# Will this change to a Trainium2 kernel pass its check?

The kernel runs 3 model parts in a row (tinystar, lstm, stablelm) on the 8 cores of one Trainium2 chip. It is written with Tile and Bass and kept as a source tree under src/, which a build step joins into one file. The check builds it, runs it in the instruction-level simulator with the race detector on, and compares the outputs with a reference. The source before the change passes.

## The change

~~~diff
--- a/src/duet.py
+++ b/src/duet.py
@@ -46,11 +46,10 @@
         project.first_rows(s, self.arena, self.c, self.ls, 6)
     def statistics(self, s):
         heads.statistics(s, self.sl)
+    def own_columns(self, s):
         load.own_input(s, self.c, self.sl, self.own)
     def turned(self, s):
         heads.turned(s, self.arena, self.c, self.sl)
-    def scaled(self, s):
-        heads.scaled(s, s.act, self.arena, self.sl, 1)
     def qkv(self, part):
         return lambda s: heads.project(s, self.arena, self.c, self.sl, part)
     def rotate(self, s):
@@ -70,13 +69,13 @@
     def pieces(self):
         low, high = (0, 1), (2, 3)
         return (
-            (self.second_drive, self.by_step(2), self.by_step(3), self.own_inputs(0), self.turn(2), self.late(3), self.drive(1, low), self.warm(2),
-             self.turn(2)),
+            (self.second_drive, self.by_step(2), self.by_step(3), self.own_inputs(0), self.turn(2), self.late(3), self.drive(1, low), self.turn(2)),
             (self.drive(1, high), self.by_step(4), self.by_step(5), self.own_inputs(1), self.columns, self.late(3), self.drive(2, low)),
-            (self.product(0), self.first_rows, self.turn(3), self.late(3), self.turned_rows(0), self.drive(2, high), self.turn(1), self.warm(2)),
-            (self.statistics, self.by_step(6), self.by_step(7), self.late(3), self.own_inputs(2), self.drive(3, low)),
-            (self.drive(3, high), self.scaled, self.turn(4), self.late(3), self.own_inputs(3), self.qkv(0)),
-            (self.turn(4), self.late(4), self.qkv(1), self.rotate, self.qkv(2)),
+            (self.product(0), self.drive(2, (2,)), self.first_rows, self.turn(3), self.late(3), self.drive(2, (3,)), self.turned_rows(0),
+             self.turn(3)),
+            (self.statistics, self.by_step(6), self.by_step(7), self.late(3), self.own_inputs(2), self.drive(3, (0, 1, 2))),
+            (self.drive(3, (3,)), self.turn(4), self.late(3), self.own_inputs(3), self.own_columns, self.qkv(0), self.turn(2)),
+            (self.turn(4), self.late(4), self.qkv(1), self.rotate),
             (self.product(1), self.queries, self.decode.prepare, self.late(4), self.turn(4), self.scores(0), self.turned_rows(1),
              self.scores(1), self.rows(0)),
             (self.late(5), self.product(2), self.rows(1), self.exp, self.turn(4), self.scores(2), self.weigh(0), self.weigh(1),
@@ -107,7 +106,6 @@
                 norm.power(lanes, c, sl, self.exchange.cc.last_trigger)
                 with Section(lanes, "centre") as s:
                     self.turned(s)
-                    self.turn(4)(s)
         self.mix()
         for half in range(2):
             self.exchange.gather(sl.mixall[half][:].rearrange("p r u b -> p r (u b)"), sl.mixt[half][:].rearrange("p u b -> p (u b)"))
@@ -134,10 +132,11 @@
             d.mix(s, 1)
             d.take(s, 0)
             d.take(s, 1)
+            self.qkv(2)(s)
+            self.turned_rows(3)(s)
             d.finish(s, 0)
-            self.turned_rows(3)(s)
+            d.spread(s, 3)
             d.mix(s, 2)
-            d.spread(s, 3)
             d.mix(s, 3)
             d.new_weights(s, 1)
             d.take(s, 2)
--- a/src/stablelm/heads.py
+++ b/src/stablelm/heads.py
@@ -12,9 +12,9 @@
     s.done(s.dve, p.mv, p.rstd, p.xn, p.x)
     for h in range(2):
         n = norm.turn(s, c, 6 + h, arena.bank16(6 + h), [p.xn[:, k * P:(k + 1) * P] for k in range(4 * h, 4 * h + 4)], ready[h])
-        if h == 0:
-            s.dve.wait(s.pe, n)
-            scaled(s, s.dve, arena, p, 0)
+        lane = (s.dve, s.act)[h]
+        lane.wait(s.pe, n)
+        scaled(s, lane, arena, p, h)
     s.done(s.pe, p.xn, c.ident, arena.pairs[3])
 def scaled(s, lane, arena, p, h):
     ps = arena.bank16(6 + h)
@@ -22,17 +22,13 @@
         i = k % 4
         norm.scale(s, lane, p.ht[:, k, :], ps[:, i * P:(i + 1) * P], p.vec[:, k:k + 1], p.vec[:, KT + k:KT + k + 1])
     s.give(6 + h, lane)
-    s.give("ht", lane)
     s.done(lane, p.ht, p.vec, arena.pairs[3])
 def project(s, arena, c, p, n):
     nc = s.lanes.nc
     bank, cols = 6 + n % 2, slice(n * OWN, (n + 1) * OWN)
     s.claim(s.pe, bank)
     ps = arena.bank(bank)[:, 0:OWN]
-    order = (*range(4), *range(8, 12), *range(4, 8), *range(12, 16))
-    for k in order:
-        if k == 4:
-            s.claim(s.pe, "ht")
+    for k in range(KT):
         nc.tensor.matmul(ps, lhsT=p.ht[:, k, :], rhs=p.w[n][:, k, :], start=k == 0, stop=False)
     k = s.pe.mark(nc.tensor.matmul(ps, lhsT=c.ones[:, 0:P], rhs=p.bias[:, cols], start=False, stop=True))
     s.give(p.w[n].name, s.pe, k)
~~~

## Review

The change moves the second scaling into heads.turned, drops the ht claim and reorders pieces in src/duet.py. What does src/duet.py hold around those pieces before the change?

~~~text
$ cat -n src/duet.py | sed -n '1,80p'
1	from src.common import norm
2	from src.common.order import Section
3	from src.common.types import Act
4	from src.common.warm import warm
5	from src.lstm import cell, project, start, steps
6	from src.lstm.config import EARLY
7	from src.stablelm import attend, heads, load, output
8	class Duet:
9	    def __init__(self, lanes, arena, c, ls, sl, keys, stream, exchange, ins, vectors):
10	        self.lanes, self.arena, self.c, self.ls, self.sl, self.stream, self.exchange = lanes, arena, c, ls, sl, stream, exchange
11	        self.keys, self.decode = keys, attend.Decode(lanes.nc, arena, c, sl)
12	        self.own, self.vectors, self.ins = lanes.dma(), vectors, ins
13	    def turn(self, n):
14	        return lambda s: self.keys.turn(s, n)
15	    def pump(self, n):
16	        return lambda s: self.stream.pump(s, n)
17	    def late(self, n):
18	        def piece(s):
19	            s.sp.wait(s.dve, s.dve.n)
20	            self.stream.pump(s, n)
21	        return piece
22	    def drive(self, i, quarters, step=(0, 1)):
23	        return lambda s: cell.drive(s, self.arena, self.c, self.ls, i, quarters, step)
24	    def second_drive(self, s):
25	        s.pe.wait(s.dve, s.dve.n)
26	        self.drive(0, range(4), (1,))(s)
27	    def columns(self, s):
28	        load.columns(s, self.arena, self.c, self.sl, 4)
29	    def warm(self, n):
30	        def piece(s):
31	            warm(s, self.arena, 5, self.c.ident[:], self.ls.w_back[:, 0, :], n)
32	            s.done(s.pe, self.c.ident)
33	        return piece
34	    def by_step(self, n):
35	        return lambda s: s.give(("inputs", n // 2), s.dve, cell.by_step(s, s.dve, self.ls, n // 2, n % 2))
36	    def own_inputs(self, i):
37	        def piece(s):
38	            s.sp.wait(s.dve, s.dve.n)
39	            project.own_columns(s, self.c, self.ls, i, self.own)
40	        return piece
41	    def product(self, i):
42	        return lambda s: project.product(s, self.arena, self.c, self.ls, i, 7)
43	    def turned_rows(self, i):
44	        return lambda s: project.turned(s, self.arena, self.c, self.ls, i, 7)
45	    def first_rows(self, s):
46	        project.first_rows(s, self.arena, self.c, self.ls, 6)
47	    def statistics(self, s):
48	        heads.statistics(s, self.sl)
49	        load.own_input(s, self.c, self.sl, self.own)
50	    def turned(self, s):
51	        heads.turned(s, self.arena, self.c, self.sl)
52	    def scaled(self, s):
53	        heads.scaled(s, s.act, self.arena, self.sl, 1)
54	    def qkv(self, part):
55	        return lambda s: heads.project(s, self.arena, self.c, self.sl, part)
56	    def rotate(self, s):
57	        heads.rotate(s, self.sl)
58	    def queries(self, s):
59	        heads.spread(s, self.arena, self.c, self.sl, self.decode)
60	    def scores(self, g):
61	        return lambda s: self.decode.scores(s, g)
62	    def rows(self, *groups):
63	        return lambda s: self.decode.rows(s, *groups)
64	    def exp(self, s):
65	        self.c.table(s, Act.Exp)
66	    def weigh(self, g):
67	        return lambda s: self.decode.weigh(s, g)
68	    def spread(self, g):
69	        return lambda s: self.decode.spread(s, g)
70	    def pieces(self):
71	        low, high = (0, 1), (2, 3)
72	        return (
73	            (self.second_drive, self.by_step(2), self.by_step(3), self.own_inputs(0), self.turn(2), self.late(3), self.drive(1, low), self.warm(2),
74	             self.turn(2)),
75	            (self.drive(1, high), self.by_step(4), self.by_step(5), self.own_inputs(1), self.columns, self.late(3), self.drive(2, low)),
76	            (self.product(0), self.first_rows, self.turn(3), self.late(3), self.turned_rows(0), self.drive(2, high), self.turn(1), self.warm(2)),
77	            (self.statistics, self.by_step(6), self.by_step(7), self.late(3), self.own_inputs(2), self.drive(3, low)),
78	            (self.drive(3, high), self.scaled, self.turn(4), self.late(3), self.own_inputs(3), self.qkv(0)),
79	            (self.turn(4), self.late(4), self.qkv(1), self.rotate, self.qkv(2)),
80	            (self.product(1), self.queries, self.decode.prepare, self.late(4), self.turn(4), self.scores(0), self.turned_rows(1),
~~~

Lines 1 to 80 of src/duet.py show that pieces returns tuples of callables that take an argument s, and that statistics also loaded own_input through self.own. How does the rest of src/duet.py order these pieces, the exchange and the final part?

~~~text
$ cat -n src/duet.py | sed -n '80,159p'
80	            (self.product(1), self.queries, self.decode.prepare, self.late(4), self.turn(4), self.scores(0), self.turned_rows(1),
81	             self.scores(1), self.rows(0)),
82	            (self.late(5), self.product(2), self.rows(1), self.exp, self.turn(4), self.scores(2), self.weigh(0), self.weigh(1),
83	             self.turned_rows(2), self.scores(3), self.rows(2, 3), self.spread(0), self.spread(1)),
84	        )
85	    def sends(self):
86	        ls, sl, gather = self.ls, self.sl, self.exchange.gather
87	        inputs = lambda n: lambda: start.send_inputs(ls, self.exchange, n)
88	        rows = lambda i: lambda: self.outputs.rows(self.exchange, ls, i)
89	        tokens = lambda: self.outputs.tokens(self.exchange, ls)
90	        return ((inputs(4), inputs(5)), (inputs(6),), (lambda: gather(sl.x[:], ls.first[:]), inputs(7)), (), (rows(0),), (), (rows(1),),
91	                (rows(2), tokens))
92	    def run(self, outputs):
93	        self.outputs = outputs
94	        lanes, arena, c, ls, sl = self.lanes, self.arena, self.c, self.ls, self.sl
95	        for n in range(EARLY):
96	            start.send_inputs(ls, self.exchange, n, hold=n == 1)
97	        with Section(lanes, "start_state") as s:
98	            start.start_state(s, arena, c, ls)
99	            c.table(s, Act.Sigmoid)
100	            load.small(s, self.ins, sl, self.vectors)
101	            s.sp.wait(s.act, s.act.n)
102	            self.stream.pump(s, 2)
103	            self.keys.turn(s, 4)
104	        for n, (pieces, sends) in enumerate(zip(self.pieces(), self.sends())):
105	            steps.run(lanes, arena, c, ls, n, self.exchange, pieces, sends)
106	            if n == 3:
107	                norm.power(lanes, c, sl, self.exchange.cc.last_trigger)
108	                with Section(lanes, "centre") as s:
109	                    self.turned(s)
110	                    self.turn(4)(s)
111	        self.mix()
112	        for half in range(2):
113	            self.exchange.gather(sl.mixall[half][:].rearrange("p r u b -> p r (u b)"), sl.mixt[half][:].rearrange("p u b -> p (u b)"))
114	        outputs.rows(self.exchange, ls, 3)
115	        outputs.store_tokens()
116	        for i in range(4):
117	            outputs.store_rows(i)
118	        for half in range(2):
119	            output.run(lanes, arena, sl, half)
120	            rows = slice(half * 64, half * 64 + 64)
121	            self.exchange.to_first(sl.y2all[half][rows], sl.y2[rows], lambda r: sl.y2all[half][rows, r, :])
122	        for half in range(2):
123	            outputs.store_last(sl.y2all[half], half)
124	    def mix(self):
125	        d = self.decode
126	        with Section(self.lanes, "mix") as s:
127	            self.stream.pump(s, len(self.stream.loads) - self.stream.sent)
128	            d.weigh(s, 2)
129	            d.weigh(s, 3)
130	            self.product(3)(s)
131	            d.mix(s, 0)
132	            d.new_weights(s, 0)
133	            d.spread(s, 2)
134	            d.mix(s, 1)
135	            d.take(s, 0)
136	            d.take(s, 1)
137	            d.finish(s, 0)
138	            self.turned_rows(3)(s)
139	            d.mix(s, 2)
140	            d.spread(s, 3)
141	            d.mix(s, 3)
142	            d.new_weights(s, 1)
143	            d.take(s, 2)
144	            d.take(s, 3)
145	            d.finish(s, 1)
~~~

The first eighty lines of src/duet.py gave the pieces, with own_inputs and own_input both using the DMA lane self.own. What do the functions in src/stablelm/heads.py touch: claims, gives, waits and done marks for ht, the banks and the weights?

~~~text
$ cat -n src/stablelm/heads.py | sed -n '1,80p'
1	from src.common import moves, norm
2	from src.common.types import P, Alu, Axis
3	from src.stablelm.config import BATCH, E, EPS, GROUPS, HEADS, KT, OWN, PER, ROT
4	def halves(p):
5	    x = p.x[:].rearrange("b r n -> b (r n)")
6	    return [x[:, h * 512:(h + 1) * 512] for h in range(2)]
7	def statistics(s, p):
8	    norm.stats(s, halves(p), p, EPS)
9	    s.done(s.dve, p.x)
10	def turned(s, arena, c, p):
11	    ready = [norm.centre(s, p.xn[:, h * 512:(h + 1) * 512], x, p) for h, x in enumerate(halves(p))]
12	    s.done(s.dve, p.mv, p.rstd, p.xn, p.x)
13	    for h in range(2):
14	        n = norm.turn(s, c, 6 + h, arena.bank16(6 + h), [p.xn[:, k * P:(k + 1) * P] for k in range(4 * h, 4 * h + 4)], ready[h])
15	        if h == 0:
16	            s.dve.wait(s.pe, n)
17	            scaled(s, s.dve, arena, p, 0)
18	    s.done(s.pe, p.xn, c.ident, arena.pairs[3])
19	def scaled(s, lane, arena, p, h):
20	    ps = arena.bank16(6 + h)
21	    for k in (*range(4 * h, 4 * h + 4), *range(8 + 4 * h, 12 + 4 * h)):
22	        i = k % 4
23	        norm.scale(s, lane, p.ht[:, k, :], ps[:, i * P:(i + 1) * P], p.vec[:, k:k + 1], p.vec[:, KT + k:KT + k + 1])
24	    s.give(6 + h, lane)
25	    s.give("ht", lane)
26	    s.done(lane, p.ht, p.vec, arena.pairs[3])
27	def project(s, arena, c, p, n):
28	    nc = s.lanes.nc
29	    bank, cols = 6 + n % 2, slice(n * OWN, (n + 1) * OWN)
30	    s.claim(s.pe, bank)
31	    ps = arena.bank(bank)[:, 0:OWN]
32	    order = (*range(4), *range(8, 12), *range(4, 8), *range(12, 16))
33	    for k in order:
34	        if k == 4:
35	            s.claim(s.pe, "ht")
36	        nc.tensor.matmul(ps, lhsT=p.ht[:, k, :], rhs=p.w[n][:, k, :], start=k == 0, stop=False)
37	    k = s.pe.mark(nc.tensor.matmul(ps, lhsT=c.ones[:, 0:P], rhs=p.bias[:, cols], start=False, stop=True))
38	    s.give(p.w[n].name, s.pe, k)
39	    lane = s.dve if n % 2 else s.act
40	    s.give(bank, lane, moves.copy_after(s, lane, p.qkv[:, cols], ps, (s.pe, k)))
41	    s.hand(s.pe, p.ht)
42	    s.done(s.pe, p.w[n], p.bias, c.ones, arena.pairs[3])
43	    s.done(lane, p.qkv, arena.pairs[3])
44	def rotate(s, p):
45	    nc = s.lanes.nc
46	    x = p.qkv[:, 0:2 * OWN].rearrange("p (h t r) -> p h t r", h=2 * HEADS, r=ROT)[:, :, 0:2, :]
47	    a, b = (p.rot[:, i, :].rearrange("p (h t r) -> p h t r", t=2, r=ROT) for i in range(2))
48	    s.dve.wait_self()
49	    s.dve.mark(nc.vector.tensor_tensor(a, x, p.cs[:, 0:2, :].unsqueeze(1).to_broadcast([P, 2 * HEADS, 2, ROT]), Alu.mult))
50	    for t in range(2):
51	        one = p.cs[:, 2 + t:3 + t, :].to_broadcast([P, 2 * HEADS, ROT])
52	        s.dve.mark(nc.vector.tensor_tensor(b[:, :, t, :], x[:, :, 1 - t, :], one, Alu.mult))
53	    s.dve.wait_self()
54	    n = s.dve.mark(nc.vector.tensor_tensor(x, a, b, Alu.add))
55	    s.dve.wait_self()
56	    q, k = p.qkv[:, 0:OWN], p.qkv[:, OWN:2 * OWN]
57	    s.dve.mark(nc.vector.tensor_tensor(k, q, k, Alu.mult))
58	    s.dve.wait_self()
59	    s.dve.mark(nc.vector.tensor_reduce(p.stat[:, 7, :], k.rearrange("p (h e) -> p h e", e=E), axis=Axis.X, op=Alu.add))
60	    moves.copy_after(s, s.act, p.qd[:], q, (s.dve, n))
61	    s.done(s.dve, p.qkv, p.rot, p.cs, p.stat)
62	    s.done(s.act, p.qkv, p.qd)
63	def regroup(s, p, ps, values, out, picks, rows=slice(0, P)):
64	    nc, n = s.lanes.nc, rows.stop - rows.start
65	    spread = p.conv[:, picks, 0:n].rearrange("p (c j) -> p c j", j=PER)
66	    cols = n // PER
67	    first = rows.start // PER
68	    wide = values[:, first:first + cols].unsqueeze(2).to_broadcast([P, cols, PER])
69	    k = s.dve.mark(nc.vector.tensor_tensor(spread, wide, p.place[:].unsqueeze(1).to_broadcast([P, cols, PER]), Alu.mult))
70	    s.pe.wait(s.dve, k)
71	    k = s.pe.mark(nc.tensor.matmul(ps[rows, 0:GROUPS], lhsT=p.conv[:, picks, 0:n], rhs=p.quarter[:], start=True, stop=True))
72	    k = moves.copy_after(s, s.dve, out[rows], ps[rows, 0:GROUPS], (s.pe, k))
73	    s.done(s.pe, p.conv, p.quarter)
74	    s.done(s.dve, p.conv, p.place, p.stat)
75	    return k
76	def spread(s, arena, c, p, decode):
77	    cleared = s.dve.mark(s.lanes.nc.vector.memset(p.qx[:], 0.0))
78	    ps = arena.bank16(6)[:, 0:2 * P]
79	    s.claim(s.pe, 6)
80	    n = moves.turn(s, c, ps, [p.qd[:, t::2] for t in range(2)])
~~~

Lines 19 to 42 of src/stablelm/heads.py show that qkv(0) claims bank 6 and formerly claimed ht, while the changed project claims the bank alone. Which files of src/ define Section and the claim, give, hand and done methods?

~~~text
$ grep -rnE 'class |def (claim|give|hand|done|wait|wait_self|mark|dma|power)\b' src
src/duet.py:8:class Duet:
src/outputs.py:4:class Outputs:
src/tinystar/start.py:60:class Arrived:
src/tinystar/plan.py:4:class Plan:
src/tinystar/attend.py:9:class Attend:
src/tinystar/attend.py:16:    def claim(self, *banks):
src/common/norm.py:16:def power(lanes, c, p, send=None):
src/common/arena.py:12:class Region:
src/common/arena.py:23:class Arena:
src/common/stream.py:2:class Load:
src/common/stream.py:8:class Slots:
src/common/stream.py:26:class Stream:
src/common/order.py:1:class Lane:
src/common/order.py:4:    def mark(self, inst, by=1):
src/common/order.py:8:    def wait(self, other, n):
src/common/order.py:12:    def wait_self(self):
src/common/order.py:14:class Lanes:
src/common/order.py:25:    def dma(self):
src/common/order.py:29:class Section:
src/common/order.py:42:    def done(self, lane, *tensors):
src/common/order.py:45:    def hand(self, lane, *tensors, skip=0):
src/common/order.py:49:    def give(self, what, lane, n=None):
src/common/order.py:51:    def claim(self, lane, *what):
src/common/consts.py:4:class Consts:
src/common/exchange.py:5:class Exchange:
src/lstm/plan.py:3:class Plan:
src/build.py:43:class Module:
src/build.py:112:            self.edit(n.lineno, line.index(n.name.encode(), line.index(b"class " if isinstance(n, ast.ClassDef) else b"def ", n.col_offset) + 4), n.name, self.prefix + n.name)
src/stablelm/plan.py:5:class Plan:
src/stablelm/attend.py:6:class Decode:
src/stablelm/keys.py:4:class Keys:
~~~

The definitions of Lane, Lanes and Section are all in src/common/order.py from line 1 to line 51 and beyond. What does each of claim, give, hand and done do, and what does the end of a Section order between engines?

~~~text
$ cat -n src/common/order.py | sed -n '1,80p'
1	class Lane:
2	    def __init__(self, engine, sem):
3	        self.engine, self.sem, self.n, self.seen = engine, sem, 0, {}
4	    def mark(self, inst, by=1):
5	        inst.then_inc(self.sem, by)
6	        self.n += by
7	        return self.n
8	    def wait(self, other, n):
9	        if n > self.seen.get(other, 0):
10	            self.engine.wait_ge(other.sem, n)
11	            self.seen[other] = n
12	    def wait_self(self):
13	        self.wait(self, self.n)
14	class Lanes:
15	    def __init__(self, tc, dmas):
16	        nc = tc.nc
17	        self.tc, self.nc = tc, nc
18	        self.spare = [tc.alloc_semaphore(f"dma{i}") for i in range(dmas)]
19	        self.pe = Lane(nc.tensor, tc.alloc_semaphore("lane_pe"))
20	        self.act = Lane(nc.scalar, tc.alloc_semaphore("lane_act"))
21	        self.dve = Lane(nc.vector, tc.alloc_semaphore("lane_dve"))
22	        self.pool = Lane(nc.gpsimd, tc.alloc_semaphore("lane_pool"))
23	        self.sp = Lane(nc.sync, None)
24	        self.dmas = []
25	    def dma(self):
26	        lane = Lane(None, self.spare.pop(0))
27	        self.dmas.append(lane)
28	        return lane
29	class Section:
30	    def __init__(self, lanes, name):
31	        self.lanes, self.name, self.keys, self.credits, self.arrivals = lanes, name, {}, {}, {}
32	        self.ends, self.hands, self.banks = {}, [], {}
33	        self.pe, self.act, self.dve, self.pool, self.sp = lanes.pe, lanes.act, lanes.dve, lanes.pool, lanes.sp
34	    def _all(self):
35	        return [self.pe, self.act, self.dve, self.pool, self.sp, *self.lanes.dmas]
36	    def __enter__(self):
37	        for lane in self._all():
38	            lane.n, lane.seen = 0, {}
39	        self.guard = self.lanes.tc.tile_critical(name=self.name, done=self.keys)
40	        self.guard.__enter__()
41	        return self
42	    def done(self, lane, *tensors):
43	        self.banks.update({(lane, t.name): (lane.n, t) for t in tensors if t.name.startswith("banks")})
44	        self.ends.setdefault(lane, {}).update((t.name, t) for t in tensors if not t.name.startswith("banks"))
45	    def hand(self, lane, *tensors, skip=0):
46	        self.hands.append((lane, lane.n + skip, tensors))
47	    def early(self, lane, *tensors):
48	        lane.engine.clobber_nop([lane.engine.lower_ap(t[:]) for t in tensors])
49	    def give(self, what, lane, n=None):
50	        self.credits.setdefault(what, []).append((lane, lane.n if n is None else n))
51	    def claim(self, lane, *what):
52	        for one in what:
53	            for other, n in self.credits.pop(one, ()):
54	                lane.wait(other, n)
55	    def arrived(self, lane, tensor):
56	        for dma, n in self.arrivals.get(tensor.name, ()):
57	            lane.wait(dma, n)
58	    def load(self, lane, out, in_, *tensors, engine=None, run=None):
59	        cap = {"max_dma_last_dim": run} if run else {}
60	        n = lane.mark((engine or self.lanes.nc.sync).dma_start(out=out, in_=in_, **cap), 16)
61	        if tensors:
62	            self.done(lane, *tensors)
63	        return n
64	    def __exit__(self, *args):
65	        if args[0] is None:
66	            for (lane, _), (n, bank) in self.banks.items():
67	                self.keys.setdefault((lane.sem, n), []).append(bank[:])
68	            for lane, n, tensors in self.hands:
69	                self.keys.setdefault((lane.sem, min(n, lane.n)), []).extend(t[:] for t in tensors)
70	            for lane in self._all():
71	                if lane.n:
72	                    self.keys.setdefault((lane.sem, lane.n), []).extend(t[:] for t in self.ends.get(lane, {}).values())
73	        return self.guard.__exit__(*args)
~~~

src/common/order.py shows that credits live inside one Section, that lane counts restart at each Section, and that the end hands Tile a list of tensors by semaphore count. Which tensors lie where, according to src/stablelm/plan.py?

~~~text
$ cat -n src/stablelm/plan.py | sed -n '1,80p'
1	from src.common.types import BF16, F32, P
2	from src.stablelm.config import BATCH, CHUNK, GROUPS, HALF, HEADS, KT, OWN, PER, ROT, RUN
3	KB = 1024
4	VALUES = (("ring", 18 * KB), ("ring", 27 * KB), ("ring", 36 * KB), ("ring", 45 * KB), ("raw", 0), ("ring", 0), ("keys", 0), ("keys", 8 * KB))
5	class Plan:
6	    def __init__(self, arena):
7	        const = arena.region("const", skip=14 * KB + 512)
8	        self.rows = const.take("sl_rows", [2 * KT, P], BF16)
9	        self.vec = const.take("sl_vec", [P, 2 * KT], F32)
10	        self.bias = const.take("sl_bias", [1, 3 * OWN], BF16)
11	        self.cs16 = const.take("sl_cs16", [P, 4, ROT], BF16)
12	        self.cs = const.take("sl_cs", [P, 4, ROT], F32)
13	        self.stack = const.take("sl_stack", [P, OWN // HEADS], BF16)
14	        self.place = const.take("sl_place", [P, PER], F32)
15	        self.quarter = const.take("sl_quarter", [P, GROUPS], F32)
16	        self.w = [arena.region("ring", skip=skip * KB).take(f"sl_w{n}", [P, KT, OWN], BF16) for n, skip in (("q", 0), ("k", 9), ("v", 54))]
17	        self.w_o = arena.region("ring", skip=9 * KB).take("sl_w_o", [P, KT, OWN], BF16)
18	        keys = arena.region("keys")
19	        self.keys = [keys.take(f"sl_k{i}", [P, CHUNK, P, 2], BF16) for i in range(BATCH // CHUNK)]
20	        keys = arena.region("keys", skip=P)
21	        self.raw = [keys.take(f"sl_raw{i}", [P, CHUNK, RUN], BF16) for i in range(BATCH // CHUNK)]
22	        places = [(name, skip + at) for name, skip in VALUES for at in (0, 4 * KB)]
23	        self.values = [arena.region(name, skip=skip).take(f"sl_v{i}", [P, CHUNK, RUN], BF16) for i, (name, skip) in enumerate(places)]
24	        early = arena.region("act")
25	        self.x = early.take("sl_x", [P, 8, P], BF16)
26	        self.xown = early.take("sl_xown", [P, OWN], BF16)
27	        self.st = early.take("sl_st", [P, 2, 6], F32)
28	        self.mv = early.take("sl_mv", [P, 2], F32)
29	        self.rstd = early.take("sl_rstd", [P, 1], F32)
30	        self.stat = early.take("sl_stat", [P, 8, GROUPS], F32)
31	        early = arena.region("act", skip=3 * KB)
32	        self.qkv = early.take("sl_qkv", [P, 3 * OWN], F32)
33	        self.rot = early.take("sl_rot", [P, 2, 8 * 2 * ROT], F32)
34	        self.qd = early.take("sl_qd", [P, OWN], BF16)
35	        self.qx = early.take("sl_qx", [P, 2, HEADS, BATCH], BF16)
36	        late = arena.region("act", skip=8 * KB)
37	        self.y2all = [late.take(f"sl_y2all{i}", [P, 8, OWN], BF16) for i in range(2)]
38	        self.xn = arena.region("act", skip=43904).take("sl_xn", [P, HALF], BF16)
39	        dead = arena.region("const", skip=2 * KB)
40	        self.scores = dead.take("sl_scores", [P, GROUPS, P], F32)
41	        self.back = dead.take("sl_back", [P, GROUPS, P], BF16)
42	        self.weights = dead.take("sl_weights", [P, GROUPS, P], BF16)
43	        self.px = [dead.take(f"sl_px{g}", [P, 2, 8, PER], BF16) for g in range(GROUPS)]
44	        self.conv = dead.take("sl_conv", [P, 2, P], F32)
45	        assert dead.at <= arena.region("const", skip=11 * KB).at
46	        self.ht = arena.region("act", skip=26112).take("sl_ht", [P, KT, P], BF16)
47	        late = arena.region("act", skip=26112)
48	        self.m1 = late.take("sl_m1", [P, HEADS, P], BF16)
49	        self.mix32 = late.take("sl_mix32", [P, OWN], F32)
50	        self.mixb = late.take("sl_mixb", [P, OWN], BF16)
51	        self.mixt = [late.take(f"sl_mixt{i}", [P, 2, P // 2], BF16) for i in range(2)]
52	        self.y2 = late.take("sl_y2", [P, OWN], BF16)
53	        late = arena.region("act", skip=30 * KB)
54	        self.mixall = [late.take(f"sl_mixall{i}", [P, 8, 2, P // 2], BF16) for i in range(2)]
~~~

src/stablelm/plan.py lines 46 to 52 put ht at 26112 of act, where m1 also starts and mix32, mixb, mixt and y2 follow behind it, and qkv(2) would now read ht inside the mix Section. Which of those tiles does src/stablelm/attend.py write before qkv(2)?

~~~text
$ cat -n src/stablelm/attend.py | sed -n '1,80p'
1	from src.common import moves
2	from src.common.types import P, Act, Alu, Axis
3	from src.stablelm.config import CHUNK, E, HEADS, OWN, PARTS, PER, SCALE
4	from src.stablelm.heads import regroup
5	SCORES, MIX = (4, 5, 0, 1), (2, 3, 4, 5)
6	class Decode:
7	    def __init__(self, nc, arena, c, p):
8	        self.nc, self.arena, self.c, self.p = nc, arena, c, p
9	        self.counts = {}
10	    def note(self, s, lane, *key):
11	        self.counts.setdefault((s, *key), []).append((lane, lane.n))
12	    def follow(self, s, lane, *key):
13	        for other, n in self.counts.get((s, *key), ()):
14	            lane.wait(other, n)
15	    def prepare(self, s):
16	        for px in self.p.px:
17	            s.dve.mark(self.nc.vector.memset(px[:], 0.0))
18	        self.note(s, s.dve, "cleared")
19	        s.done(s.dve, *self.p.px)
20	    def scores(self, s, g):
21	        nc, p, bank = self.nc, self.p, SCORES[g]
22	        s.claim(s.pe, bank)
23	        ps = self.arena.bank(bank)[:, 0:P].rearrange("p (h b) -> p h b", b=PER)
24	        for keys in p.keys[PARTS * g:PARTS * (g + 1)]:
25	            s.claim(s.pe, ("turned", keys.name))
26	        self.follow(s, s.pe, "queries")
27	        for b in range(g * PER, (g + 1) * PER):
28	            keys = p.keys[b // CHUNK]
29	            for t in range(2):
30	                last = nc.tensor.matmul(ps[:, :, b % PER], lhsT=keys[:, b % CHUNK, :, t], rhs=p.qx[:, t, :, b], start=b % PER + t == 0,
31	                                        stop=b % PER + t == PER, skip_group_check=True)
32	        s.pe.mark(last)
33	        self.note(s, s.pe, "scored", g)
34	        for keys in p.keys[PARTS * g:PARTS * (g + 1)]:
35	            s.give(keys.name, s.pe)
36	        s.done(s.pe, p.qx, self.arena.pairs[bank // 2], *p.keys[PARTS * g:PARTS * (g + 1)])
37	    def turned_scores(self, g):
38	        return self.arena.bank(SCORES[g])[:, P:2 * P]
39	    def rows(self, s, *groups):
40	        p, counts = self.p, []
41	        for g in groups:
42	            self.follow(s, s.act, "scored", g)
43	            counts.append(moves.copy(s, s.act, p.scores[:, g, :], self.arena.bank(SCORES[g])[:, 0:P]))
44	            s.done(s.act, p.scores, self.arena.pairs[SCORES[g] // 2])
45	        for g, n in zip(groups, counts):
46	            s.pe.wait(s.act, n)
47	            s.pe.mark(self.nc.tensor.transpose(self.turned_scores(g), p.scores[:, g, :], self.c.ident32[:]))
48	            self.note(s, s.pe, "rows", g)
49	            s.done(s.pe, p.scores, self.arena.pairs[SCORES[g] // 2], self.c.ident32)
50	    def weigh(self, s, g):
51	        nc, p, pair = self.nc, self.p, self.arena.pairs[SCORES[g] // 2]
52	        col = lambda i: p.stat[:, i, g:g + 1]
53	        self.follow(s, s.dve, "rows", g)
54	        s.dve.mark(nc.vector.reduce_max(col(1), self.turned_scores(g), axis=Axis.X))
55	        s.dve.wait_self()
56	        n = s.dve.mark(nc.vector.tensor_scalar(col(1), col(1), col(0), -SCALE, Alu.max, Alu.mult))
57	        s.act.wait(s.dve, n)
58	        s.act.mark(nc.scalar.activation(p.weights[:, g, :], self.turned_scores(g), Act.Exp, bias=col(1), scale=SCALE, accum_out=col(3)))
59	        s.act.mark(nc.scalar.activation(col(2), col(0), Act.Exp, bias=col(1), scale=SCALE))
60	        s.give(SCORES[g], s.act)
61	        self.note(s, s.act, "weighed", g)
62	        s.done(s.dve, p.stat, pair)
63	        s.done(s.act, p.stat, p.weights, pair)
64	    def spread(self, s, g):
65	        nc, p = self.nc, self.p
66	        col = lambda i: p.stat[:, i, g:g + 1]
67	        self.follow(s, s.dve, "weighed", g)
68	        s.dve.mark(nc.vector.tensor_tensor(col(4), col(3), col(2), Alu.add))
69	        s.dve.wait_self()
70	        s.dve.mark(nc.vector.reciprocal(col(4), col(4)))
71	        s.dve.wait_self()
72	        s.dve.mark(nc.vector.tensor_scalar(p.weights[:, g, :], p.weights[:, g, :], col(4), None, Alu.mult))
73	        s.dve.mark(nc.vector.tensor_tensor(col(5), col(2), col(4), Alu.mult))
74	        s.dve.wait_self()
75	        s.dve.mark(nc.vector.transpose(p.back[:, g, :], p.weights[:, g, :]))
76	        s.dve.wait_self()
77	        src = p.back[:, g, :].rearrange("p (r s b) -> p r s b", r=2, s=2)
78	        out = p.px[g][:].rearrange("p r (h s) b -> p h r s b", s=2)
79	        s.act.wait(s.dve, s.dve.n)
80	        self.follow(s, s.act, "cleared")
~~~

Hazards open so far: ht bytes shared with m1 and its neighbours, the dropped ht claim, and own_input moved. What do the later lines of src/stablelm/attend.py do in take, new_weights, finish and mix?

~~~text
$ cat -n src/stablelm/attend.py | sed -n '81,150p'
81	        for h in range(HEADS):
82	            rows = slice(h * PER, (h + 1) * PER)
83	            moves.copy(s, s.dve if h < 2 else s.act, out[rows, h], src[rows])
84	        for lane in (s.act, s.dve):
85	            self.note(s, lane, "spread", g)
86	            s.done(lane, p.stat, p.weights, p.back, p.px[g])
87	    def mix(self, s, g):
88	        nc, p, bank = self.nc, self.p, MIX[g]
89	        s.claim(s.pe, bank)
90	        self.follow(s, s.pe, "spread", g)
91	        ps = self.arena.bank(bank)[:, 0:8 * PER]
92	        for b in range(g * PER, (g + 1) * PER):
93	            values, at = p.values[b // CHUNK], b % PER * 8
94	            s.arrived(s.pe, values)
95	            for pair in range(2):
96	                last = nc.tensor.matmul(ps[:, at:at + 8], lhsT=values[:, b % CHUNK, pair * P:(pair + 1) * P], rhs=p.px[g][:, pair, :, b % PER],
97	                                        start=at == 0 and pair == 0, stop=b % PER == PER - 1 and pair == 1, skip_group_check=True)
98	        s.pe.mark(last)
99	        self.note(s, s.pe, "mixed", g)
100	        s.done(s.pe, p.px[g], self.arena.pairs[bank // 2], *p.values[PARTS * g:PARTS * (g + 1)])
101	    def take(self, s, g):
102	        p, pair = self.p, self.arena.pairs[MIX[g] // 2]
103	        src = self.arena.bank(MIX[g])[:, 0:8 * PER].rearrange("p (b h s) -> p s h b", h=HEADS, s=2)
104	        for t, lane in enumerate((s.act, s.dve)):
105	            rows = slice(t * E, (t + 1) * E)
106	            self.follow(s, lane, "mixed", g)
107	            moves.copy(s, lane, p.m1[rows, :, g * PER:(g + 1) * PER], src[rows, t])
108	            self.note(s, lane, "taken", g)
109	            s.give(MIX[g], lane)
110	            s.done(lane, p.m1, pair)
111	    def new_weights(self, s, half):
112	        rows = slice(half * 64, half * 64 + 64)
113	        for g in (2 * half, 2 * half + 1):
114	            self.follow(s, s.dve, "spread", g)
115	        s.dve.wait_self()
116	        s.claim(s.pe, 6)
117	        s.give(6, s.dve, regroup(s, self.p, self.arena.bank(6), self.p.stat[:, 5, :], self.p.stat[:, 6, :], half, rows))
118	    def finish(self, s, half):
119	        nc, p = self.nc, self.p
120	        rows = slice(half * 64, half * 64 + 64)
121	        for g in (2 * half, 2 * half + 1):
122	            self.follow(s, s.pe, "taken", g)
123	        s.claim(s.pe, half)
124	        ps = self.arena.bank(half)[rows, 0:OWN]
125	        for h in range(HEADS):
126	            last = nc.tensor.matmul(ps[:, h * E:(h + 1) * E], lhsT=p.m1[:, h, rows], rhs=p.stack[:], start=h == 0, stop=h == 3, skip_group_check=True)
127	        n = s.pe.mark(last)
128	        heads = lambda t: t.rearrange("p (h e) -> p h e", e=E)
129	        new = heads(p.qkv[rows, 2 * OWN:])
130	        s.dve.wait_self()
131	        s.dve.mark(nc.vector.tensor_tensor(heads(p.mix32[rows, :]), new, p.stat[rows, 6, :].unsqueeze(2).to_broadcast([64, HEADS, E]), Alu.mult))
132	        s.dve.wait_self()
133	        s.dve.wait(s.pe, n)
134	        n = s.dve.mark(nc.vector.tensor_tensor(p.mixb[rows, :], p.mix32[rows, :], ps, Alu.add))
135	        s.claim(s.pe, 7)
136	        s.pe.wait(s.dve, n)
137	        out = self.arena.bank16(7)[:, 0:P]
138	        n = moves.turn(s, self.c, out, [p.mixb[rows, u * P:(u + 1) * P] for u in range(2)], rows)
139	        s.give(7, s.dve, moves.copy_after(s, s.dve, p.mixt[half][:].rearrange("p u b -> p (u b)"), out, (s.pe, n)))
140	        s.done(s.pe, p.m1, p.stack, p.mixb, self.c.ident, self.arena.pairs[0], self.arena.pairs[3])
141	        s.hand(s.dve, p.mixt[half])
142	        s.done(s.dve, p.mix32, p.mixb, p.stat, p.qkv, self.arena.pairs[0], self.arena.pairs[3])
~~~

Lines 101 to 110 of src/stablelm/attend.py show take writing m1 on two engines after mixed, and the diff puts qkv(2), which reads ht, after both takes. Does src/common/arena.py give ht and m1 separate Tile tiles or raw overlapping bytes?

~~~text
$ cat -n src/common/arena.py | sed -n '1,60p'
1	from src.common.types import BF16, F32, P, U8
2	KB = 1024
3	SIZES = {F32: 4, BF16: 2, U8: 1}
4	REGIONS = {
5	    "const": (0, 17 * KB),
6	    "act": (17 * KB, 47616),
7	    "ring": (17 * KB + 47616, 63 * KB),
8	    "raw": (80 * KB + 47616, 16 * KB),
9	    "keys": (96 * KB + 47616, 64 * KB + 128),
10	}
11	END = 160 * KB + 47616 + 128
12	class Region:
13	    def __init__(self, arena, name, start, size):
14	        self.arena, self.name, self.at, self.end = arena, name, start, start + size
15	    def take(self, name, shape, dtype):
16	        size = SIZES[dtype]
17	        for n in shape[1:]:
18	            size *= n
19	        at = self.at
20	        self.at += -(-size // 32) * 32
21	        assert self.at <= self.end, f"{name} ends {self.at - self.end} bytes behind region {self.name}"
22	        return self.arena.place(name, shape, dtype, at)
23	class Arena:
24	    def __init__(self, nc):
25	        self.nc = nc
26	        self.base = -(-nc.sbuf_base // 32) * 32
27	        self.slab = nc.alloc_sbuf_tensor("arena", [P, END + 32], U8)
28	        self.pairs = [nc.alloc_psum_tensor(f"banks{2 * i}{2 * i + 1}", [P, 1024], F32) for i in range(4)]
29	    def place(self, name, shape, dtype, at):
30	        return self.nc.alloc_sbuf_tensor_at(name, list(shape), dtype, offset=self.base + at)
31	    def region(self, name, skip=0):
32	        start, size = REGIONS[name]
33	        return Region(self, name, start + skip, size - skip)
34	    def bank(self, i, n=1):
35	        first = i % 2 * 512
36	        return self.pairs[i // 2][:, first:first + 512 * n]
37	    def bank16(self, i, n=1):
38	        return self.bank(i, n).bitcast(BF16)
~~~

The mapping of overlaps by Section is decided in the library behind tile_critical, which src/common/order.py calls with done keys. What do the pages in docs say of tile_critical, of done=, and of tensors that share bytes at fixed offsets?

~~~text
$ grep -rnE 'done=|tile_critical|alloc_sbuf_tensor_at' docs
(library or docs, not printed)
~~~

The grep in docs pointed to trainium-docs/programming-models/02-tile.md lines 118 to 160, which say a section body is raw Bass and that, with done=, Tile treats tensors which alloc_sbuf_tensor_at placed on shared bytes under different names as aliases, whose accesses it orders in the code around the bodies and where a body begins or ends. What do the items on aliases inside one body and on left-out tensors say?

~~~text
$ cat -n docs/trainium-docs/programming-models/02-tile.md | sed -n '147,172p'
(library or docs, not printed)
~~~

The lines in 02-tile.md leave the order among the instructions of one body to the kernel, so ht against m1 in mix rests on the code. Take writes m1 after mixed, and the change puts qkv(2) into the same body, so no section edge lies between that write and the read of ht; turned_rows(3) stands between qkv(2) and finish. Does src/lstm/project.py make either engine wait there?

~~~text
$ cat -n src/lstm/project.py | sed -n '1,70p'
1	import concourse.bass as bass
2	from src.common import moves
3	from src.common.types import P, Alu
4	from src.lstm.config import FT, KT, SEQS
5	def own_columns(s, c, p, i, lane):
6	    src = p.xs[i][:, :, bass.ds(c.pid % FT, 1), :].rearrange("p t f b -> p t (f b)")
7	    s.load(lane, p.xown[:, 2 * i:2 * i + 2, :], src, p.xown, p.xs[i])
8	def product(s, arena, c, p, i, bank):
9	    nc = s.lanes.nc
10	    ps = arena.bank(bank)[:, 0:2 * SEQS]
11	    s.claim(s.pe, bank)
12	    for k in range(KT):
13	        last = nc.tensor.matmul(ps, lhsT=p.w_own[:, k, :], rhs=p.state[i][:, :, k, :], start=k == 0, stop=k == KT - 1)
14	    s.dve.wait(s.pe, s.pe.mark(last))
15	    n = s.dve.mark(nc.vector.scalar_tensor_tensor(p.yt[:].rearrange("p t b -> p (t b)"), ps, p.b_own[:, 0:1],
16	                                                  p.xown[:, 2 * i:2 * i + 2, :].rearrange("p t b -> p (t b)"), Alu.add, Alu.add))
17	    s.give(bank, s.dve)
18	    s.give("yt", s.dve, n)
19	    s.done(s.pe, p.w_own, p.state[i], arena.pairs[bank // 2])
20	    s.done(s.dve, p.yt, p.b_own, p.xown, arena.pairs[bank // 2])
21	def turned(s, arena, c, p, i, bank):
22	    ps = arena.bank16(bank)[0:SEQS, 0:2 * P]
23	    s.claim(s.pe, bank, "yt")
24	    n = moves.turn(s, c, ps, [p.yt[:, t, :] for t in range(2)])
25	    s.give(bank, s.act, moves.copy_after(s, s.act, p.y1[i][:].rearrange("p t u -> p (t u)"), ps, (s.pe, n)))
26	    s.done(s.pe, p.yt, c.ident, arena.pairs[bank // 2])
27	    s.hand(s.act, p.y1[i])
28	    s.done(s.act, arena.pairs[bank // 2])
29	def first_rows(s, arena, c, p, bank):
30	    ps = arena.bank16(bank)[:, 0:P]
31	    s.claim(s.pe, bank, "yt")
32	    n = moves.turn(s, c, ps, [p.yt[:].rearrange("p t b -> p (t b)")[:, 0:P]])
33	    s.give(bank, s.dve, moves.copy_after(s, s.dve, p.first[:], ps, (s.pe, n)))
34	    s.done(s.pe, p.yt)
35	    s.hand(s.dve, p.first)
~~~

No wait on those lines orders take with the read of ht by qkv(2) in mix. Which outcome does the check print?

## Verdict

1. The change moves qkv(2) from step 5 into mix, after take(0) and take(1), and drops the ht claim.
2. src/stablelm/plan.py lines 46 to 48 place ht and m1 both at 26112 of act. Before, ht was last read in step 5 and m1 first written in mix, so the section edges ordered them as aliases. 02-tile.md leaves the order among the instructions of one body to the kernel.
3. take (src/stablelm/attend.py lines 101 to 110) lets the scalar and vector lanes write m1 after "mixed". The tensor engine in qkv(2) claims bank 6 alone, whose credit comes from the earlier new_weights copy. Nothing orders those writes with the matmuls that read ht[:, 0:4]. This likely fires.
4. finish (lines 129 to 133) reads the v columns of qkv on the vector lane. Ahead of that read, finish makes it wait for itself alone; its wait for the tensor engine, on line 133, comes after the read, and neither is a wait for the scalar lane's copy of qkv(2). turned_rows(3) adds no vector wait. This is a second unordered pair.
5. The ht claim in step 4: centre lists ht as done on both lanes, so the section edge covers it.
6. own_input's neighbours in act remain open. A data race is the likelier outcome.

Forecast: data race.

## The check

~~~text
tile_stack_tinystar_lstm_stablelm.py: 35 modules, 1617 lines
E   concourse.bass_interp.WorkerRaceCondition: Worker process crashed during simulation: 2 (exit code 1), 3 (exit code 1), 4 (exit code 1), 5 (exit code 1), 6 (exit code 1), 7 (exit code 1), 8 (exit code 1)
E   Worker 2 raised bass_rust.RaceCondition: Single-core race (core 1)
E   WRITE(timed_kernel/sl_m1_262) without proper synchronization with prior op READ(timed_kernel/sl_ht_261) which is PE instruction #1858, but this WRITE is only synchronized with PE instructions through #1793.
E   Prior Instruction I-4173 :  PE Matmult wait:S[dma0]>=160 out=[dt.float32@banks67_set:[[1024, 128], [1, 256]]] in=[dt.bfloat16@timed_kernel/sl_wv_190_set:[[4096, 128], [1, 256]], dt.bfloat16@timed_kernel/sl_ht_261_set:[[2048, 128], [1, 128]]] start_tensor_calc=True stop_tensor_calc=False tile_size=(128, 128) tile_position=(0, 0)  layer=timed_kernel
E   Current Instruction I-4167 : DVE TensorCopy wait:S[DMAHOSTGEN3_88]>=80 out=[dt.bfloat16@timed_kernel/sl_m1_262_set+32768:[[512, 64], [128, 4], [1, 32]]] in=[dt.float32@banks23_set+65537:[[1024, 64], [2, 4], [8, 32]]]  update:S[lane_dve]++1 layer=timed_kernel
E   Prior READ AP: PhysicalAccessPattern(ap=[[2048, 128], [1, 128]], offset=0, dtype=dt.bfloat16, dynamic_ap_info=None, memref='timed_kernel/sl_ht_261', memsetref='timed_kernel/sl_ht_261_set', shape_register=None, bass_ap=None)
E   Current WRITE AP: PhysicalAccessPattern(ap=[[512, 64], [128, 4], [1, 32]], offset=32768, dtype=dt.bfloat16, dynamic_ap_info=None, memref='timed_kernel/sl_m1_262', memsetref='timed_kernel/sl_m1_262_set', shape_register=None, bass_ap=None)
E   Shadow view of prior READ:1395
E   Shadow view of current WRITE:2616
E   Prior Instruction Traceback:
E     File "test_sim_stack_tinystar_lstm_stablelm.py", line 1161, in test_tile_stack_tinystar_lstm_stablelm
E       _rtest()
E     File "test_sim_stack_tinystar_lstm_stablelm.py", line 867, in test_tile_stack_tinystar_lstm_stablelm
E       _ret = tile_stack_tinystar_lstm_stablelm_kernel(tc, ins, outs)
E     File "src/main.py:9, in tile_stack_tinystar_lstm_stablelm_kernel
E       schedule__run(tc, ins, outs)
E     File "src/schedule.py:47, in schedule__run
E       duet__Duet(lanes, arena, c, ls, sl, keys, stream, exchange, ins, vectors).run(outputs)
E     File "src/duet.py:109, in run
E       self.mix()
E     File "src/duet.py:135, in mix
E       self.qkv(2)(s)
E     File "src/duet.py:54, in <lambda>
E       return lambda s: stablelm_heads__project(s, self.arena, self.c, self.sl, part)
E     File "src/stablelm/heads.py:32, in stablelm_heads__project
E       nc.tensor.matmul(ps, lhsT=p.ht[:, k, :], rhs=p.w[n][:, k, :], start=k == 0, stop=False)
E   Current Instruction Traceback:
E     File "test_sim_stack_tinystar_lstm_stablelm.py", line 1161, in test_tile_stack_tinystar_lstm_stablelm
E       _rtest()
E     File "test_sim_stack_tinystar_lstm_stablelm.py", line 867, in test_tile_stack_tinystar_lstm_stablelm
E       _ret = tile_stack_tinystar_lstm_stablelm_kernel(tc, ins, outs)
E     File "src/main.py:9, in tile_stack_tinystar_lstm_stablelm_kernel
E       schedule__run(tc, ins, outs)
E     File "src/schedule.py:47, in schedule__run
E       duet__Duet(lanes, arena, c, ls, sl, keys, stream, exchange, ins, vectors).run(outputs)
E     File "src/duet.py:109, in run
E       self.mix()
E     File "src/duet.py:133, in mix
E       d.take(s, 0)
E     File "src/stablelm/attend.py:107, in take
...
E     File "src/common/moves.py:11, in common_moves__copy
E       return lane.mark((nc.scalar.copy if lane is s.act else nc.vector.tensor_copy)(out, in_))
E   caused by RuntimeError: in instruction I-4167: OpDebugInfo(OpDebugInfoData { op_name: None, tensorizer_id: None, filename: Some("tile_stack_tinystar_lstm_stablelm.py"), lineno: Some(259), bass_funcname: Some("common_moves__copy"), kernel_name: Some("test_tile_stack_tinystar_lstm_stablelm:timed_kernel"), 
E   (The other workers' errors are in this exception's `raised`, and on stderr.)
1 failed
~~~

## Finding the cause

The message confirms the unordered pair: take(0) at src/duet.py line 133 writes m1 while qkv(2) at line 135 reads ht. Moving m1 off those bytes needs a free kilobyte. Which tiles of src/lstm/plan.py lie in the ring and act regions?

~~~text
$ cat -n src/lstm/plan.py | sed -n '1,70p'
1	from src.common.types import BF16, F32, P
2	from src.lstm.config import FT, HID, KT, PER, SEQS, STEPS
3	class Plan:
4	    def __init__(self, arena):
5	        early = arena.region("act", skip=3072)
6	        self.xt = [early.take(f"ls_xt{n}", [P, 8, FT * PER], BF16) for n in range(STEPS)]
7	        act = arena.region("act", skip=12 * 1024)
8	        self.state = [act.take(f"ls_state{i}", [P, 2, KT, SEQS], BF16) for i in range(4)]
9	        self.h0t = act.take("ls_h0t", [P, KT, SEQS], BF16)
10	        self.xs = [act.take(f"ls_xs{i}", [P, 2, FT, SEQS], BF16) for i in range(4)]
11	        self.xown = act.take("ls_xown", [P, STEPS, SEQS], BF16)
12	        self.send = [act.take(f"ls_send{i}", [P, SEQS], BF16) for i in range(2)]
13	        self.cell = [act.take(f"ls_cell{i}", [P, SEQS], F32) for i in range(2)]
14	        self.gate = act.take("ls_gate", [P, 4, SEQS], F32)
15	        self.prod = act.take("ls_prod", [P, 2, SEQS], F32)
16	        self.xsend = act.take("ls_xsend", [P, STEPS, FT, PER], BF16)
17	        self.yt = act.take("ls_yt", [P, 2, SEQS], BF16)
18	        self.y1 = [act.take(f"ls_y1{i}", [SEQS, 2, P], BF16) for i in range(4)]
19	        self.y0 = arena.region("act", skip=46080).take("y0", [P, FT * P], BF16)
20	        const = arena.region("const", skip=11 * 1024)
21	        self.w_own = const.take("ls_w_own", [P, KT, P], BF16)
22	        self.b_in = const.take("ls_b_in", [1, 4 * P], BF16)
23	        self.b_own = const.take("ls_b_own", [P, 1], F32)
24	        raw = arena.region("raw")
25	        self.w_in = raw.take("ls_w_in", [P, KT, 4 * P], BF16)
26	        self.w_back = raw.take("ls_w_back", [P, KT, 4 * P], BF16)
27	        self.h0 = [arena.region("ring", skip=(8 + 9 * i) * 1024).take(f"ls_h0{i}", [SEQS, HID // 2], BF16) for i in range(2)]
28	        late = arena.region("ring", skip=62 * 1024)
29	        self.c0 = late.take("ls_c0", [SEQS, P], BF16)
30	        self.b_row = late.take("ls_b_row", [1, P], BF16)
31	        self.first = late.take("ls_first", [P, P], BF16)
~~~

src/lstm/plan.py line 27 puts h0 at 8 and 17 KB of ring, each [96, 512] in bf16, so 1 KB lies there between w_k, w_q and the values. Which other tiles in src/ are placed in ring, and where is m1 read or written?

~~~text
$ grep -rnE '"ring"|\.m1\b|mix32|h0\[|ls\.h0\b|slots' src
src/tinystar/project.py:49:    p.slots.free(s, w)
src/tinystar/project.py:61:        counts = queries(s, arena, p, l, p.slots.take(), tiles)
src/tinystar/plan.py:40:        ring = arena.region("ring")
src/tinystar/plan.py:41:        self.slots = Slots([ring.take(f"ts_w{i}", [P, 6, D], BF16) for i in range(7)])
src/tinystar/ffn.py:39:                p.slots.free(s, weights[t // 6])
src/tinystar/ffn.py:51:        w_o = p.slots.take()
src/tinystar/ffn.py:54:        p.slots.free(s, w_o)
src/tinystar/ffn.py:63:        ups = [p.slots.take() for _ in range(4)]
src/tinystar/ffn.py:68:        downs = [p.slots.take() for _ in range(4)]
src/tinystar/ffn.py:76:        p.slots.free(s, *downs)
src/tinystar/load.py:51:    loads = [p.slots.load(view("tinystar_w_q")), p.slots.halves(w_o[0], w_o[1])]
src/tinystar/load.py:52:    return loads + [p.slots.load(up[:, :, b * D:(b + 1) * D]) for b in range(4)] + [p.slots.load(down[b]) for b in range(4)]
src/schedule.py:25:    slots = ts.slots.tensors
src/schedule.py:29:    start = [c0.over(slots[6]), h0a.over(slots[0]), h0b.over(slots[1]), *rest]
src/schedule.py:30:    heads = [*(half.over(slots[0]) for half in w_q), *(half.over(slots[1]) for half in w_k)]
src/common/arena.py:7:    "ring": (17 * KB + 47616, 63 * KB),
src/lstm/start.py:22:    n = moves.turn(s, c, ps, [p.h0[k // 4][:, k % 4 * P:(k % 4 + 1) * P] for k in range(KT)], slice(0, SEQS))
src/lstm/plan.py:27:        self.h0 = [arena.region("ring", skip=(8 + 9 * i) * 1024).take(f"ls_h0{i}", [SEQS, HID // 2], BF16) for i in range(2)]
src/lstm/plan.py:28:        late = arena.region("ring", skip=62 * 1024)
src/stablelm/plan.py:4:VALUES = (("ring", 18 * KB), ("ring", 27 * KB), ("ring", 36 * KB), ("ring", 45 * KB), ("raw", 0), ("ring", 0), ("keys", 0), ("keys", 8 * KB))
src/stablelm/plan.py:16:        self.w = [arena.region("ring", skip=skip * KB).take(f"sl_w{n}", [P, KT, OWN], BF16) for n, skip in (("q", 0), ("k", 9), ("v", 54))]
src/stablelm/plan.py:17:        self.w_o = arena.region("ring", skip=9 * KB).take("sl_w_o", [P, KT, OWN], BF16)
src/stablelm/plan.py:48:        self.m1 = late.take("sl_m1", [P, HEADS, P], BF16)
src/stablelm/plan.py:49:        self.mix32 = late.take("sl_mix32", [P, OWN], F32)
src/stablelm/attend.py:107:            moves.copy(s, lane, p.m1[rows, :, g * PER:(g + 1) * PER], src[rows, t])
src/stablelm/attend.py:110:            s.done(lane, p.m1, pair)
src/stablelm/attend.py:126:            last = nc.tensor.matmul(ps[:, h * E:(h + 1) * E], lhsT=p.m1[:, h, rows], rhs=p.stack[:], start=h == 0, stop=h == 3, skip_group_check=True)
src/stablelm/attend.py:131:        s.dve.mark(nc.vector.tensor_tensor(heads(p.mix32[rows, :]), new, p.stat[rows, 6, :].unsqueeze(2).to_broadcast([64, HEADS, E]), Alu.mult))
src/stablelm/attend.py:134:        n = s.dve.mark(nc.vector.tensor_tensor(p.mixb[rows, :], p.mix32[rows, :], ps, Alu.add))
src/stablelm/attend.py:140:        s.done(s.pe, p.m1, p.stack, p.mixb, self.c.ident, self.arena.pairs[0], self.arena.pairs[3])
src/stablelm/attend.py:142:        s.done(s.dve, p.mix32, p.mixb, p.stat, p.qkv, self.arena.pairs[0], self.arena.pairs[3])
~~~

The second pair in finish hangs on which lane copies the v columns and at what count the vector lane waits. What do copy, copy_after and turn in src/common/moves.py mark and wait for?

~~~text
$ cat -n src/common/moves.py | sed -n '1,40p'
1	from src.common.types import P
2	def turn(s, c, out, tiles, rows=slice(0, P)):
3	    n, at = rows.stop - rows.start, 0
4	    for t in tiles:
5	        cols = t.shape[-1]
6	        last = s.lanes.nc.tensor.transpose(out[0:cols, at:at + n], t, c.ident[rows, rows])
7	        at += n
8	    return s.pe.mark(last)
9	def copy(s, lane, out, in_):
10	    nc = s.lanes.nc
11	    return lane.mark((nc.scalar.copy if lane is s.act else nc.vector.tensor_copy)(out, in_))
12	def copy_after(s, lane, out, in_, *counts):
13	    for other, n in counts:
14	        lane.wait(other, n)
15	    return copy(s, lane, out, in_)
~~~

The lines of moves show that copy runs on the lane it is given, which line 39 of src/stablelm/heads.py makes the scalar lane for qkv(2); the placing of tinystar tiles in ring decides whether another tile shares the kilobyte at 17 KB when mix runs. What does src/tinystar/plan.py place there?

~~~text
$ cat -n src/tinystar/plan.py | sed -n '1,60p'
1	from src.common.stream import Slots
2	from src.common.types import BF16, F32, P
3	from src.tinystar.config import B_Q, D, E, FFN, G_M, GROUPS, JT, KT, LAYERS, PARTS, VECTORS
4	class Plan:
5	    def __init__(self, arena):
6	        act = arena.region("act")
7	        self.x = [act.take(f"ts_x{h}", [P, part.stop - part.start], F32) for h, part in enumerate(PARTS)]
8	        self.kvall = [act.take("ts_kvall0", [P, 8, P], BF16)]
9	        self.wkv = [act.take("ts_wkv0", [P, KT, P], BF16)]
10	        act = arena.region("act", skip=12 * 1024)
11	        self.kvall.append(act.take("ts_kvall1", [P, 8, P], BF16))
12	        self.wkv.append(act.take("ts_wkv1", [P, KT, P], BF16))
13	        self.xn = act.take("ts_xn", [P, D], BF16)
14	        self.ht = act.take("ts_ht", [P, KT, P], BF16)
15	        self.qt = act.take("ts_qt", [P, GROUPS, 512], BF16)
16	        self.kt = act.take("ts_kt", [P, JT, P], BF16)
17	        self.kv = act.take("ts_kv", [P, P], BF16)
18	        self.vrow = act.take("ts_vrow", [P, JT, P], BF16)
19	        self.vt = act.take("ts_vt", [P, JT, E + 2], BF16)
20	        self.st = act.take("ts_st", [P, 2, 6], F32)
21	        self.mv = act.take("ts_mv", [P, 2], F32)
22	        self.rstd = act.take("ts_rstd", [P, 1], F32)
23	        self.top = act.take("ts_top", [P, 12], BF16)
24	        self.pt = [act.take(f"ts_pt{i}", [P, 512], BF16) for i in range(4)]
25	        self.inv = act.take("ts_inv", [P, 4], F32)
26	        self.quotient = act.take("ts_quotient", [P, 4, E], BF16)
27	        self.mix = act.take("ts_mix", [P, KT, P], BF16)
28	        self.hid = act.take("ts_hid", [P, FFN // P, P], BF16)
29	        self.tokens = arena.region("act", skip=37 * 1024).take("ts_tokens", [P, D], BF16)
30	        const = arena.region("const", skip=2048)
31	        self.mask = const.take("ts_mask", [P, 2 * P], BF16)
32	        late = arena.region("act", skip=43904)
33	        assert act.at <= late.at
34	        self.maskt = late.take("ts_maskt", [P, 2, P], BF16)
35	        self.rows = [const.take(f"ts_rows{l}", [1, 2 * D], BF16) for l in range(LAYERS)]
36	        self.vrows = [const.take(f"ts_vrows{l}", [VECTORS - B_Q, P], BF16) for l in range(LAYERS)]
37	        self.vec16 = [const.take(f"ts_vec16{l}", [P, G_M], BF16) for l in range(LAYERS)]
38	        self.other16 = [const.take(f"ts_other16{l}", [P, B_Q - G_M], BF16) for l in range(LAYERS)]
39	        self.vec = [const.take(f"ts_vec{l}", [P, VECTORS], F32) for l in range(LAYERS)]
40	        ring = arena.region("ring")
41	        self.slots = Slots([ring.take(f"ts_w{i}", [P, 6, D], BF16) for i in range(7)])
~~~

src/tinystar/plan.py shows slots of 9 KB from the start of ring, the second ending at 18 KB, and they are the last claimants besides h0. qkv(2) also reads c.ones in mix. Where does src/common place ones against the late tiles at 2 KB of const?

~~~text
$ grep -rnE '\.ones\b|region\(|\.take\(' src/common
src/common/arena.py:31:    def region(self, name, skip=0):
src/common/consts.py:7:        region = arena.region("const")
src/common/consts.py:8:        self.ident = region.take("ident", [P, P], BF16)
src/common/consts.py:9:        self.ones = region.take("ones", [1, 2 * P], BF16)
src/common/consts.py:10:        self.core = region.take("core_col", [P, 1], F32)
src/common/consts.py:11:        self.minus_half = region.take("minus_half", [P, 1], F32)
src/common/consts.py:12:        ident32 = self.ident32 = region.take("ident32", [P, P], F32)
src/common/consts.py:13:        self.count = count = region.take("count8", [P, 8], F32)
src/common/consts.py:15:        self.spark = region.take("spark", [P, 1], F32)
src/common/consts.py:23:            s.dve.mark(nc.vector.memset(self.ones[:], 1.0))
src/common/consts.py:30:            s.done(s.dve, self.ident, self.ones, self.minus_half, ident32)
~~~

The grep shows ones near the start of const, after ident alone, and the dead tiles start at 2 KB, so qkv(2) may read ones in mix. Unordered pairs remain to cure: m1 over ht, and in finish the read of v against its copy and the write of mix32 over ht. Does moving m1 and adding one wait let the kernel pass?

The message names DVE's write of sl_m1 in take(0) (src/duet.py line 133, src/stablelm/attend.py line 107) against the tensor engine's read of sl_ht in qkv(2) (src/duet.py line 135, src/stablelm/heads.py line 32). src/stablelm/plan.py lines 46 to 48 put both at 26112 of act. The vector lane's last wait for the tensor engine before take(0) is for the matmul in new_weights(0), ahead of qkv(2), so it knows the tensor engine through #1793 while the read is #1858. The change set this off by moving qkv(2) from step 5 into mix, which removed the section edge. The same move leaves finish(0) reading the v columns of qkv, and writing mix32 over ht, with no wait of the vector lane for the scalar lane's copy. The kilobyte at 17 KB of ring held h0 and a tinystar slot, both finished by then.

~~~diff
--- a/src/duet.py
+++ b/src/duet.py
@@ -133,6 +133,7 @@
             d.take(s, 0)
             d.take(s, 1)
             self.qkv(2)(s)
+            s.dve.wait(s.act, s.act.n)
             self.turned_rows(3)(s)
             d.finish(s, 0)
             d.spread(s, 3)
--- a/src/stablelm/plan.py
+++ b/src/stablelm/plan.py
@@ -45,7 +45,7 @@
         assert dead.at <= arena.region("const", skip=11 * KB).at
         self.ht = arena.region("act", skip=26112).take("sl_ht", [P, KT, P], BF16)
         late = arena.region("act", skip=26112)
-        self.m1 = late.take("sl_m1", [P, HEADS, P], BF16)
+        self.m1 = arena.region("ring", skip=17 * KB).take("sl_m1", [P, HEADS, P], BF16)
         self.mix32 = late.take("sl_mix32", [P, OWN], F32)
         self.mixb = late.take("sl_mixb", [P, OWN], BF16)
         self.mixt = [late.take(f"sl_mixt{i}", [P, 2, P // 2], BF16) for i in range(2)]
~~~

The kernel likely passes. take writes bytes that ht does not share, so qkv(2) still overlaps the takes, and the vector lane waits for the scalar copy of v, which itself follows the last read of ht, before finish(0) reads v and writes mix32.

~~~text
tile_stack_tinystar_lstm_stablelm.py: 35 modules, 1618 lines
Relative error of output 0 in the simulator: 4.513e-03
Relative error of output 1 in the simulator: 4.837e-03
Relative error of output 2 in the simulator: 5.944e-03
1 passed
~~~

The fix was run again with one part left out at a time (lines of the changed kernel):
- src/duet.py:136: needed; without it: E   concourse.bass_interp.WorkerRaceCondition: Worker process crashed during simulation: 1 (exit code 1), 2 (exit code 1), 3 (exit code 1), 4 (exit code 1), 5 (exit code 1), 6 (exit code 1), 7 (exit c
- src/stablelm/plan.py:48: needed; without it: E   concourse.bass_interp.WorkerRaceCondition: Worker process crashed during simulation: 2 (exit code 1), 3 (exit code 1), 4 (exit code 1), 5 (exit code 1), 7 (exit code 1)

## Why

The change moved qkv(2) from step 5 into mix, behind take(0) and take(1), with m1 and ht both at 26112 of act (src/stablelm/plan.py). The vector lane's last wait for the tensor engine before take(0) stands in new_weights(0), ahead of qkv(2); the first run raised RaceCondition for its write of sl_m1, synchronized only through PE #1793, against the read of sl_ht at #1858. Moving m1 to 17 KB of ring and adding a vector wait for the scalar lane passed; leaving out either part gave WorkerRaceCondition. That wait covers finish(0)'s read of v and its write of mix32 over ht; the runs do not isolate which raced.

In these versions, m1 on ht's bytes held with ht's last read in an earlier section and failed with both unordered in one body; m1 elsewhere plus the vector wait passed.

Read before the verdict: src/duet.py:1-80, src/duet.py:80-159, src/stablelm/heads.py:1-80, src/common/order.py:1-80, src/stablelm/plan.py:1-80, src/stablelm/attend.py:1-80, src/stablelm/attend.py:81-150, src/common/arena.py:1-60, docs/trainium-docs/programming-models/02-tile.md:147-172, src/lstm/project.py:1-70.
